# Will this change to a Trainium2 kernel pass its check?

The kernel runs 3 model parts in a row (starcoder3, gmlpb, pe) on the 8 cores of one Trainium2 chip. It is written with Tile and Bass and kept as a source tree under src/, which a build step joins into one file. The check builds it, runs it in the instruction-level simulator with the race detector on, and compares the outputs with a reference. The source before the change passes.

## The change

~~~diff
--- a/src/gmlp/order.py
+++ b/src/gmlp/order.py
@@ -8,25 +8,22 @@
     for b in (0, 1):
         enter.norm_in(s, b, x, ready)
         fill(s, 11 - 2 * b)
-        if b == 0:
-            eplan.load(s, ("w_k", "w_q", "w_v", "w_o", "w_up"), [s.m["wu_over"]])
-        else:
+        if b:
             down.own(s, 0, range(4, 5), s.down_ring, s.act)
         enter.turn(s, b, ring)
         enter.seed(s, b, big)
         fill(s, 2)
         enter.project(s, b, big)
         if b == 0:
-            plan.load_win(s, 1, 1, (0, 1), [s.m["sv"], (s.pe, s.pe.n)])
+            win0_over = (s.pe, s.pe.n)
         else:
-            eplan.load(s, ("w_down",), [s.m["sv"]])
             down.send_rows(s, 0, [s.m["sv"]])
         fill(s, 20)
         gate.mix(s, b, big)
         if b == 0:
-            plan.load_win(s, 1, 1, (2, 3), [s.m["gate"]])
-            plan.load_win(s, 1, 0, range(4), ())
+            eplan.load(s, ("w_k", "w_q", "w_v"), [s.m["gate"], win0_over])
             eplan.load_bias(s)
+            plan.load_wout(s, 1, 1, [s.m["wu_over"]])
             down.settle(s)
             down.send(s, 0, 4, 1, after=s.m["gate"])
         gate.seed(s, b, big, x, ready)
@@ -43,7 +40,10 @@
             down.send(s, 1)
         x = out
     gate.send(s, ready)
-    s.sp.wait(s.m["all1", 0])
+    eplan.load(s, ("w_o",), [s.m["all1", 0]])
+    for j in (4, 5):
+        down.load(s, j)
+    eplan.load(s, ("w_up", "w_down"), ())
     eplan.load_scale(s, s.els, "ls_a", None)
     eplan.load_scale(s, s.elm, "ls_m", None)
     s.m["block1_over"] = [(s.pe, s.pe.n), (s.dve, s.dve.n), (s.act, s.act.n)]
--- a/src/gmlp/plan.py
+++ b/src/gmlp/plan.py
@@ -2,8 +2,8 @@
 from src.common.plan import region
 from src.gmlp.config import N
 def place(s):
-    s.win = [region(s, "E").take(f"win{b}", [128, 2, 4, 1536]) for b in (0, 1)]
-    places = [[("C", 6144), ("C", 12288)], [("E", 24576), ("F", 15360)]]
+    s.win = [region(s, x).take(f"win{b}", [128, 2, 4, 1536]) for b, x in enumerate("EF")]
+    places = [[("C", 6144), ("C", 12288)], [("E", 24576), ("A", 15360)]]
     s.wout = [[region(s, *x).take(f"wout{b}_{h}", [128, 6, 512]) for h, x in enumerate(p)] for b, p in enumerate(places)]
     d = region(s, "D")
     s.wpos_raw = d.take("wpos_raw", [128, 4, 512])
@@ -23,8 +23,8 @@
     assert d.at_ <= d.first + 24 * 1024
     s.bin_rows, s.bout_rows = [s.rows_a, s.rows_c], [s.rows_a[96:97, :512], s.rows_a[96:97, 512:]]
 def load_first(s, after):
-    load_win(s, 0, 1, range(4), ())
-    load_win(s, 0, 0, range(4), after)
+    load_win(s, 0, 1)
+    load_win(s, 0, 0, after)
     load_wout(s, 1, 0)
 def load_wout(s, b, h, after=()):
     mark = s.stream.load(s.wout[b][h], rows(s.ins[N + f"w_out{b}"])[:, 6 * h : 6 * h + 6], after)
@@ -41,11 +41,9 @@
     s.m["gsbs"] = []
     for b in (0, 1):
         s.m["gsbs"] += [st.load(s.gs[b], ins[N + f"g_s{b}"].partition_broadcast(128)), st.load(s.bs[b], ins[N + f"b_s{b}"].partition_broadcast(128))]
-def load_win(s, b, side, ks, after):
-    s.sp.wait(*after)
+def load_win(s, b, side, after=()):
     w = rows(s.ins[N + f"w_in{b}"])[:, :, 1536 * side : 1536 * side + 1536]
-    for k in ks:
-        s.m.setdefault(("win", b, side), []).append(s.stream.load(s.win[b][:, side, k : k + 1], w[:, k : k + 1]))
+    s.m["win", b, side] = s.stream.slices(s.win[b][:, side], w, 2, after)
 def load_wpos1(s):
     s.m["wpos", 1] = s.stream.load(s.wpos_raw, rows(s.ins[N + "w_pos1"]), s.m["pos_turned", 0])
 def load_bias1(s):
--- a/src/pe/plan.py
+++ b/src/pe/plan.py
@@ -4,15 +4,15 @@
 from src.common.plan import region
 from src.pe.config import N, T, D, TILES
 def place(s):
-    f, a, c, d = region(s, "E"), region(s, "A"), region(s, "C", 6144), region(s, "D")
-    s.ew = {n: a.take("e" + n, [128, k, m]) for n, k, m in (("w_k", 8, 128), ("w_q", 8, 128), ("w_v", 8, 128), ("w_o", 8, 128), ("w_up", 8, 512), ("w_down", 4, D))}
+    f, a, c, d, e = region(s, "F"), region(s, "A", 21504), region(s, "C", 6144), region(s, "D"), region(s, "E")
+    s.ew = {n: e.take("e" + n, [128, k, m]) for n, k, m in (("w_k", 8, 128), ("w_q", 8, 128), ("w_v", 8, 128), ("w_o", 8, 128), ("w_up", 8, 512), ("w_down", 4, D))}
     s.all1 = c.take("all1", [128, 4, 512])
     s.emixall = c.take("emixall", [128, 8, T])
     s.els = c.take("els", [128, 128])
-    under = lambda x, name, shape, dtype=F32: region(s, "E", x).take(name, shape, dtype)
+    under = lambda x, name, shape, dtype=F32: region(s, "F", x).take(name, shape, dtype)
     at = a.at_ - a.first
     s.etmp = Ring([region(s, "A", at + 3072 * i).take(f"etmp{i}", [128, 2, T], F32) for i in range(2)])
-    s.ehT, s.eh2 = a.take("ehT", [128, 8, T]), a.take("eh2", [128, 8, T])
+    s.ehT, s.eh2, s.elm = a.take("ehT", [128, 8, T]), a.take("eh2", [128, 8, T]), a.take("elm", [48, D])
     s.erows = under(f.at_ - f.first, "erows", [2, 2, T], BF)
     s.eq, s.ek, s.evT = (f.take(n, [128, T]) for n in ("eq", "ek", "evT"))
     s.ev = f.take("ev", [128, TILES, 128])
@@ -28,7 +28,6 @@
     assert f.at_ - f.first <= 24 * 1024
     s.ejunk = region(s, "F", 24 * 1024 + 1792).take("ejunk", [128, 128])
     s.epart, s.egot, s.y2 = d.take("epart", [128, TILES, D]), d.take("egot", [128, TILES, D]), d.take("y2", [48, D])
-    s.elm = region(s, "F", 21504).take("elm", [48, D])
     s.ebo = region(s, "F", 24 * 1024 + 1536).take("ebo", [1, 128])
     s.all2 = [s.nc.dram_tensor(f"all2_{h}", [T, 512], s.y2.dtype) for h in range(2)]
     s.out1 = s.nc.dram_tensor("out1", [2, 512, 256], s.y2.dtype)
--- a/src/star/down.py
+++ b/src/star/down.py
@@ -8,7 +8,8 @@
     b = region(s, "B")
     s.wd = [b.take(f"wd{j}", [128, 6, 512]) for j in range(6)]
     s.bd80 = region(s, "F", 15360).take("bd80", [80, D])
-    s.part = [region(s, "F", 5120 * (j % SLOTS)).take(f"part{j}", [128, TILES, 512]) for j in range(6)]
+    s.part = [region(s, "C").take("part0", [128, TILES, 512])]
+    s.part += [region(s, "A", 5120 * (j % SLOTS)).take(f"part{j}", [128, TILES, 512]) for j in range(1, 6)]
     s.got = [region(s, "G", s.xown_byte + 4096).take("got0", [128, TILES, 512])]
     s.got += [region(s, x, at).take(f"got{j}", [128, TILES, 512]) for j, x, at in ((1, "B", 0), (2, "B", 6144), (3, "D", 24576), (4, "B", 12288), (5, "D", 14336))]
     s.y0 = region(s, "C").take("y0", [80, D])
@@ -35,7 +36,7 @@
         last = pe.e.matmul(ps, lhsT=s.hid[:, k, t * 128 : (t + 1) * 128], rhs=s.wd[j][:, k], start=k == 0, stop=k == 5)
     done = pe.mark(last)
     def empty():
-        over = (s.m["attention_over"], s.m["part_sent", j - SLOTS] if j >= SLOTS else None)
+        over = (s.m["attention_over"], s.m["part_sent", j - SLOTS] if j > SLOTS else None)
         clock.wait(done, *over)
         out = s.part[j][:, t]
         mark = clock.mark(clock.e.copy(out, ps) if clock is s.act else clock.e.tensor_copy(out, ps))
@@ -59,7 +60,7 @@
     js, first, rows = slice(j * 512, (j + 1) * 512), 16 * tiles[0], 16 * (tiles[-1] + 1)
     res = s.x2s.rearrange("p R f -> p (R f)")[:rows, js]
     b, ps, mark = fold(s, s.got[j], tiles, rows, s.m["got", j], ring, res, s.m["x2b"])
-    clock.wait(mark)
+    clock.wait(mark, *s.m["part_sent", 0])
     out, src = s.y0[first:rows, js], ps[first:]
     done = clock.mark(clock.e.copy(out, src) if clock is s.act else clock.e.tensor_copy(out, src))
     ring.give(b, done)
--- a/src/star/order.py
+++ b/src/star/order.py
@@ -122,10 +122,11 @@
     s.m["attention_over"] = [(s.pe, s.pe.n), (s.dve, s.dve.n), (s.act, s.act.n), (s.pool, s.pool.n), *s.m["mix_read"]]
     ring = B(2, 3, 4)
     s.down_ring = B(5, 6, 7)
+    norm2.turn(s, 2, s.flip_ring)
     for m in range(6):
         _whole(s, up.block(s, 0, m, ring))
-        if m in (1, 3, 5):
-            norm2.turn(s, 2 + m // 2, s.flip_ring)
+        if m in (1, 4):
+            norm2.turn(s, 3 + m // 3, s.flip_ring)
         if m == 1:
             norm2.normalise(s, 4)
     down.send_residual(s)
@@ -143,11 +144,9 @@
     gplan.load_second(s, [(s.pe, s.pe.n)])
     eplan.load_early(s, [(s.act, s.act.n)])
     down.add_bias(s)
-    for j in (2, 3):
-        down.load(s, j)
-    gplan.load_wout(s, 1, 1, [s.m["x2b"]])
-    for j in (4, 5):
-        down.load(s, j)
+    for side in (1, 0):
+        gplan.load_win(s, 1, side, [s.m["x2b"]])
+    down.load(s, 2)
     for m in range(6):
         _whole(s, up.block(s, 2, m, ring))
         if m == 1:
@@ -166,6 +165,7 @@
     s.sp.wait(*up2_over, *s.m["got", 0])
     gplan.load_wpos1(s)
     gplan.load_bias1(s)
+    down.load(s, 3)
     down.own(s, 0, range(4), s.down_ring, s.act)
 def _whole(s, steps):
     for _ in steps:
~~~

## Review

The diff moves tiles between regions A, C, E and F through region(s, ...) in src/gmlp/plan.py, src/pe/plan.py and src/star/down.py. This grep asks where region is defined and which tiles every file places in each lettered region.

~~~text
$ grep -rnE 'region\(|def region|\.take\(' src
src/pe/mlp.py:7:        b, ps = ring.take(pe)
src/pe/mlp.py:15:        i, tmp = s.etmp.take(dve)
src/pe/mlp.py:29:            b, ps = ring.take(pe)
src/pe/plan.py:7:    f, a, c, d = region(s, "E"), region(s, "A"), region(s, "C", 6144), region(s, "D")
src/pe/plan.py:8:    s.ew = {n: a.take("e" + n, [128, k, m]) for n, k, m in (("w_k", 8, 128), ("w_q", 8, 128), ("w_v", 8, 128), ("w_o", 8, 128), ("w_up", 8, 512), ("w_down", 4, D))}
src/pe/plan.py:9:    s.all1 = c.take("all1", [128, 4, 512])
src/pe/plan.py:10:    s.emixall = c.take("emixall", [128, 8, T])
src/pe/plan.py:11:    s.els = c.take("els", [128, 128])
src/pe/plan.py:12:    under = lambda x, name, shape, dtype=F32: region(s, "E", x).take(name, shape, dtype)
src/pe/plan.py:14:    s.etmp = Ring([region(s, "A", at + 3072 * i).take(f"etmp{i}", [128, 2, T], F32) for i in range(2)])
src/pe/plan.py:15:    s.ehT, s.eh2 = a.take("ehT", [128, 8, T]), a.take("eh2", [128, 8, T])
src/pe/plan.py:17:    s.eq, s.ek, s.evT = (f.take(n, [128, T]) for n in ("eq", "ek", "evT"))
src/pe/plan.py:18:    s.ev = f.take("ev", [128, TILES, 128])
src/pe/plan.py:20:    s.exn = Ring([f.take(f"exn{i}", [128, 512]) for i in range(3)])
src/pe/plan.py:21:    s.epT = Ring([f.take(f"epT{i}", [128, TILES, T]) for i in range(2)])
src/pe/plan.py:24:    s.ehown, s.emix = f.take("ehown", [128, T]), f.take("emix", [128, T])
src/pe/plan.py:25:    s.ex2, s.exown = f.take("ex2", [128, TILES, 128]), f.take("exown", [128, TILES, 128])
src/pe/plan.py:26:    s.ehid, s.ex2s = f.take("ehid", [128, 4, T]), f.take("ex2s", [48, 8, 128])
src/pe/plan.py:27:    s.ehn = Ring([f.take(f"ehn{i}", [128, 128]) for i in range(2)])
src/pe/plan.py:29:    s.ejunk = region(s, "F", 24 * 1024 + 1792).take("ejunk", [128, 128])
src/pe/plan.py:30:    s.epart, s.egot, s.y2 = d.take("epart", [128, TILES, D]), d.take("egot", [128, TILES, D]), d.take("y2", [48, D])
src/pe/plan.py:31:    s.elm = region(s, "F", 21504).take("elm", [48, D])
src/pe/plan.py:32:    s.ebo = region(s, "F", 24 * 1024 + 1536).take("ebo", [1, 128])
src/pe/plan.py:35:    g = region(s, "G", 2304, 4864)
src/pe/plan.py:36:    s.ecos, s.esin = g.take("ecos", [128, T]), g.take("esin", [128, T])
src/pe/plan.py:37:    s.eraw = [g.take(f"eraw{i}", [128, TILES, 32]) for i in range(2)]
src/pe/plan.py:38:    q = region(s, "G", s.xown_byte, s.xown_byte + 4096)
src/pe/plan.py:39:    r = region(s, "G", s.xown_byte + 8192, s.q_byte)
src/pe/plan.py:40:    s.ewide[0] = r.take("ewide0", [128, TILES, 128])
src/pe/plan.py:41:    s.e_rope = [Ring([x.take(f"erope_{n}{i}", [128, T]) for i in range(2)]) for n, x in zip("sab", (q, q, r))]
src/pe/plan.py:42:    s.est, s.egot_st, s.etot = q.take("est", [128, TILES, 2], F32), q.take("egot_st", [128, 8, TILES, 2], F32), q.take("etot", [128, TILES, 2], F32)
src/pe/plan.py:43:    s.egb, s.egw, s.evals = q.take("egb", [128, 8, 2]), q.take("egw", [128, 4, 2], F32), q.take("evals", [128, TILES, 2], F32)
src/pe/plan.py:44:    s.ehilo = q.take("ehilo", [128, TILES, 2, 2])
src/pe/plan.py:45:    s.esmall, s.eln = q.take("esmall", [128, 3, TILES], F32), q.take("eln", [128, TILES, 8], F32)
src/pe/enter.py:19:    banks = [r.take(pe) for r in rings]
src/pe/enter.py:21:        slot, xn = s.exn.take(dve)
src/pe/attend.py:6:    b, ps = ring.take(pe)
src/pe/attend.py:26:    b, ps = ring.take(pe)
src/pe/qkv.py:10:    i, ps = ring.take(pe)
src/pe/qkv.py:25:    slot, q = s.e_rope[0].take(dve)
(153 lines in all)
~~~

The grep stopped at 40 of 153 lines, in src/pe: etmp's place in A comes from a.at_ - a.first, and region's definition was not among them. Following src/pe/plan.py line 4's import from src.common.plan, this grep asks how region sets the offset and what other files place in the letters.

~~~text
$ grep -rnE 'def (region|take|place|slices|load)\(|"(A|C|E|F)"|"EF"|\.first|at_ |SLOTS ?=|TILES.*=|SIZES|\bREGION|Region' src
src/pe/config.py:2:T, D, TILES = 384, 1024, 3
src/pe/plan.py:6:def place(s):
src/pe/plan.py:7:    f, a, c, d = region(s, "E"), region(s, "A"), region(s, "C", 6144), region(s, "D")
src/pe/plan.py:12:    under = lambda x, name, shape, dtype=F32: region(s, "E", x).take(name, shape, dtype)
src/pe/plan.py:13:    at = a.at_ - a.first
src/pe/plan.py:14:    s.etmp = Ring([region(s, "A", at + 3072 * i).take(f"etmp{i}", [128, 2, T], F32) for i in range(2)])
src/pe/plan.py:16:    s.erows = under(f.at_ - f.first, "erows", [2, 2, T], BF)
src/pe/plan.py:19:    s.espread = under(f.at_ - f.first, "espread", [128, 2, T])
src/pe/plan.py:23:    s.ewide = [None, under(f.at_ - f.first, "ewide1", [128, TILES, 128], BF)]
src/pe/plan.py:28:    assert f.at_ - f.first <= 24 * 1024
src/pe/plan.py:29:    s.ejunk = region(s, "F", 24 * 1024 + 1792).take("ejunk", [128, 128])
src/pe/plan.py:31:    s.elm = region(s, "F", 21504).take("elm", [48, D])
src/pe/plan.py:32:    s.ebo = region(s, "F", 24 * 1024 + 1536).take("ebo", [1, 128])
src/pe/plan.py:52:def load(s, names, after):
src/schedule.py:28:def place(s):
src/schedule.py:43:    s.q_byte = g.at_ - g.first
src/common/clock.py:30:    def take(self, clock):
src/common/arena.py:21:class Region:
src/common/arena.py:23:        self.arena, self.first, self.last, self.at_ = arena, first, last, first
src/common/arena.py:24:    def take(self, name, shape, dtype=BF):
src/common/arena.py:29:        self.at_ += (n + 31) // 32 * 32
src/common/arena.py:30:        assert self.at_ <= self.last, (name, self.at_, self.last)
src/common/arena.py:33:        self.at_ = self.first
src/common/banks.py:11:    def take(self, clock):
src/common/stream.py:8:    def load(self, out, in_, after=()):
src/common/stream.py:15:    def slices(self, out, in_, step, after=()):
src/common/consts.py:10:def place(s, region):
src/common/plan.py:1:from src.common.arena import Region
src/common/plan.py:5:    "A": (30, 66),
src/common/plan.py:7:    "C": (102, 120),
src/common/plan.py:9:    "E": (150, 180),
src/common/plan.py:10:    "F": (180, 206),
src/common/plan.py:12:def region(s, span, first=0, last=None):
src/common/plan.py:14:    return Region(s.arena, a * KB + first, a * KB + last if last else b * KB)
src/common/vectors.py:9:def place(s, region):
src/common/vectors.py:12:def load(s):
src/build.py:158:def load(name):
src/build.py:181:    def place(name):
src/gmlp/plan.py:4:def place(s):
src/gmlp/plan.py:5:    s.win = [region(s, "E").take(f"win{b}", [128, 2, 4, 1536]) for b in (0, 1)]
(66 lines in all)
~~~

Region is built at src/common/plan.py line 14 and stores first with the offset in it at src/common/arena.py line 23; the letters' bounds were partly printed, and of the other files' tiles only gmlp's win was. Read next is all of src/common/plan.py: which kilobyte spans does region use?

~~~text
$ cat -n src/common/plan.py | sed -n '1,20p'
1	from src.common.arena import Region
2	from src.common.kit import KB
3	SPANS = {
4	    "G": (0, 30),
5	    "A": (30, 66),
6	    "B": (66, 102),
7	    "C": (102, 120),
8	    "D": (120, 150),
9	    "E": (150, 180),
10	    "F": (180, 206),
11	}
12	def region(s, span, first=0, last=None):
13	    a, b = SPANS[span]
14	    return Region(s.arena, a * KB + first, a * KB + last if last else b * KB)
~~~

The spans are in kilobytes, A from 30 to 66, and first is added to a span's base, so at in src/pe/plan.py becomes 0 and etmp0, etmp1 land at the start of A, where the diff puts part3 and part4. Where does src/pe/order.py use etmp, and in what order?

~~~text
$ cat -n src/pe/order.py | sed -n '1,75p'
1	from src.common import consts
2	from src.common.kit import ACT
3	from src.pe import attend, enter, mlp, out, plan, qkv
4	from src.star import down
5	from src.star.order import fill
6	def run(s):
7	    B = s.banks.ring
8	    own = lambda j, ring: down.own(s, j, range(5), ring, s.act)
9	    consts.build_late(s)
10	    s.preload(ACT.Exp)
11	    qkv.tables(s, B(1, 2))
12	    own(1, s.down_ring)
13	    fill(s, 26)
14	    enter.own_columns(s, s.pid["pool"])
15	    plan.store_y1(s)
16	    down.settle(s)
17	    down.send(s, 2, after=s.m["all1", 0])
18	    down.send(s, 3)
19	    enter.normalise(s, [B(i) for i in (1, 2, 3, 4)])
20	    own(2, s.down_ring)
21	    down.send_rows(s, 1)
22	    big, small = B(1, 2), B(3, 4)
23	    sr, tr, mr = B(0, 2), B(3, 4), B(1)
24	    k, q = qkv.block(s, "w_k", big), qkv.block(s, "w_q", big)
25	    qkv.evacuate(s, "w_k", k, big, small)
26	    v = qkv.block(s, "w_v", big)
27	    qkv.evacuate(s, "w_q", q, big, small)
28	    qkv.evacuate(s, "w_v", v, big, small)
29	    for u in range(9):
30	        if u < 6:
31	            attend.scores(s, u, sr)
32	            attend.start(s, u, sr)
33	            fill(s, 3 if u else 5)
34	        if 1 <= u < 7:
35	            attend.finish(s, u - 1)
36	        if u == 1:
37	            qkv.turn_v(s, small)
38	        if u == 6:
39	            down.settle(s)
40	            down.send(s, 4)
41	        if u in (5, 8):
42	            attend.product(s, (u - 5) // 3, mr)
43	        if u == 7:
44	            fill(s, 4)
45	        if 2 <= u < 8:
46	            attend.turn(s, u - 2, tr)
47	    attend.send(s)
48	    s.preload(ACT.Gelu_apprx_tanh)
49	    own_ring, out_ring = B(0, 1), B(2, 3)
50	    own(3, own_ring)
51	    fill(s, 12)
52	    out.weight_sums(s, B(4))
53	    for t in range(3):
54	        out.tile(s, t, out_ring)
55	    out.send_stats(s)
56	    fill(s, 3)
57	    out.send_x2(s, B(4))
58	    own(4, own_ring)
59	    fill(s, 99)
60	    down.settle(s)
61	    down.send(s, 5)
62	    out.statistics(s, [B(3), B(4)])
63	    down.send_rows(s, 2, [s.m["eh2"]])
64	    mlp.up(s, B(1, 2, 3, 4))
65	    out.send_residual(s)
66	    own(5, own_ring)
67	    down.send_rows(s, 3)
68	    mlp.down(s, B(4, 5, 6, 7))
69	    mlp.own(s, B(1, 2))
~~~

mlp.up at line 64 comes after the sends of part4 (line 40) and part5 (line 61). Open hazards: etmp over part3 and part4, win1 over bd80, A and F leftovers, part0 over y0, the wd3 to wd5 loads. How does src/star/down.py fill, send and fence the parts?

~~~text
$ cat -n src/star/down.py | sed -n '1,80p'
1	from src.common.fold import fold
2	from src.common.kit import ALU, rows
3	from src.common.plan import region
4	from src.star.config import N, CHUNKS, TILES, D
5	SLOTS = 3
6	ROWS = ((0, 1), (1, 2), (3, 2), (5, 1))
7	def place(s):
8	    b = region(s, "B")
9	    s.wd = [b.take(f"wd{j}", [128, 6, 512]) for j in range(6)]
10	    s.bd80 = region(s, "F", 15360).take("bd80", [80, D])
11	    s.part = [region(s, "F", 5120 * (j % SLOTS)).take(f"part{j}", [128, TILES, 512]) for j in range(6)]
12	    s.got = [region(s, "G", s.xown_byte + 4096).take("got0", [128, TILES, 512])]
13	    s.got += [region(s, x, at).take(f"got{j}", [128, TILES, 512]) for j, x, at in ((1, "B", 0), (2, "B", 6144), (3, "D", 24576), (4, "B", 12288), (5, "D", 14336))]
14	    s.y0 = region(s, "C").take("y0", [80, D])
15	    s.all0 = [s.nc.dram_tensor(f"all0_{r}", [2 * n, 640, 256], s.y0.dtype) for r, (_, n) in enumerate(ROWS)]
16	def load(s, j, after=()):
17	    s.m["wd", j] = s.stream.load(s.wd[j], rows(s.ins[N + "w_down"])[:, :, 512 * j : 512 * j + 512], after)
18	def load_bias(s, after):
19	    s.m["bd80"] = s.stream.load(s.bd80, s.ins[N + "b_down"].partition_broadcast(80), after)
20	def send_residual(s):
21	    s.m["x2s"] = s.exchange.scatter("x2", s.x2s, s.x2, "R (S p) i f -> S (i p) R f", [s.m["x2", t] for t in range(TILES)])
22	    s.m["residual_sent"] = s.exchange.read
23	def add_bias(s):
24	    x = s.x2s.rearrange("p R f -> p (R f)")
25	    s.dve.wait(s.m["x2s"], s.m["bd80"])
26	    s.m["x2b"] = s.dve.mark(s.dve.e.tensor_tensor(x, x, s.bd80, ALU.add))
27	def partial(s, j, t, ring, clock):
28	    pe = s.pe
29	    c = next(i for i, (f, n) in enumerate(CHUNKS) if f <= t < f + n)
30	    b, ps = ring.take(pe)
31	    pe.wait(s.m["hid", c], s.m["wd", j])
32	    for k in range(6):
33	        if k:
34	            yield
35	        last = pe.e.matmul(ps, lhsT=s.hid[:, k, t * 128 : (t + 1) * 128], rhs=s.wd[j][:, k], start=k == 0, stop=k == 5)
36	    done = pe.mark(last)
37	    def empty():
38	        over = (s.m["attention_over"], s.m["part_sent", j - SLOTS] if j >= SLOTS else None)
39	        clock.wait(done, *over)
40	        out = s.part[j][:, t]
41	        mark = clock.mark(clock.e.copy(out, ps) if clock is s.act else clock.e.tensor_copy(out, ps))
42	        ring.give(b, mark)
43	        s.m["partial", j, t] = mark
44	    s.unsettled = empty
45	    yield
46	def settle(s):
47	    empty, s.unsettled = s.unsettled, None
48	    if empty:
49	        empty()
50	def send(s, j, t0=0, n=TILES, after=None):
51	    marks = [s.m["partial", j, t] for t in range(t0, t0 + n)]
52	    if (j, t0) == (0, 0):
53	        marks.append(s.exchange.signal("free", [s.m["residual_sent"], *s.m["h_read"]]))
54	    tiles = slice(t0, t0 + n)
55	    mark = s.exchange.scatter(f"dn{j}_{t0}", s.got[j][:, tiles], s.part[j][:, tiles], "R (S p) i f -> S (R p) i f", [*marks, after])
56	    s.m.setdefault(("got", j), []).append(mark)
57	    s.m.setdefault(("part_sent", j), []).append(s.exchange.read)
58	def own(s, j, tiles, ring, clock):
59	    js, first, rows = slice(j * 512, (j + 1) * 512), 16 * tiles[0], 16 * (tiles[-1] + 1)
60	    res = s.x2s.rearrange("p R f -> p (R f)")[:rows, js]
61	    b, ps, mark = fold(s, s.got[j], tiles, rows, s.m["got", j], ring, res, s.m["x2b"])
62	    clock.wait(mark)
63	    out, src = s.y0[first:rows, js], ps[first:]
64	    done = clock.mark(clock.e.copy(out, src) if clock is s.act else clock.e.tensor_copy(out, src))
65	    ring.give(b, done)
66	    s.m["folded", j, tiles[0]] = mark
67	    s.m["y0", j] = [*s.m.get(("y0", j), []), done]
68	def send_rows(s, r, after=()):
69	    f, w = ROWS[r]
70	    out = s.all0[r][:, :, :].rearrange("c (i s p) f -> s i p c f", s=8, p=16)
71	    ready = [*(m for j in range(f, f + w) for m in s.m["y0", j]), *after]
72	    s.m["all0", r] = s.exchange.to_root(f"y0_{r}", lambda rank: [(out[rank], s.y0[:, f * 512 : (f + w) * 512])], ready)
~~~

Lines 31-57 answer it: parts are filled behind attention_over and, for j >= SLOTS, part_sent, and scatter reads them into got, exchange.read being the send's mark; SLOTS is 3, so part3 is at A 0 and part4 at A 5120. From pe/order.py line 64: what does mlp.up wait for before writing etmp?

~~~text
$ cat -n src/pe/mlp.py | sed -n '1,62p'
1	from src.common.fold import fold_halves
2	from src.common.kit import ALU, ACT
3	from src.pe.config import T, TILES
4	def up(s, ring):
5	    pe, act, dve, blocks = s.pe, s.act, s.dve, []
6	    for m in range(4):
7	        b, ps = ring.take(pe)
8	        pe.wait(s.m["e", "w_up"], s.m["eh2"])
9	        for k in range(8):
10	            last = pe.e.matmul(ps[:, :T], lhsT=s.ew["w_up"][:, k, m * 128 : (m + 1) * 128], rhs=s.eh2[:, k], start=k == 0, stop=k == 7)
11	        blocks.append((b, ps[:, :T], pe.mark(last)))
12	    rstd, shift = s.espread[:, 0], s.espread[:, 1]
13	    dve.wait(*s.m["spread"], s.m["egw"])
14	    for m, (b, ps, done) in enumerate(blocks):
15	        i, tmp = s.etmp.take(dve)
16	        dve.wait(done)
17	        x = dve.mark(dve.e.tensor_tensor(tmp[:, 0], ps, rstd, ALU.mult))
18	        ring.give(b, x)
19	        dve.wait(x)
20	        x = dve.mark(dve.e.scalar_tensor_tensor(tmp[:, 1], shift, s.egw[:, m, 0:1], tmp[:, 0], ALU.mult, ALU.add))
21	        act.wait(x)
22	        mark = act.mark(act.e.activation(s.ehid[:, m], tmp[:, 1], ACT.Gelu_apprx_tanh, bias=s.egw[:, m, 1:2], scale=1.0))
23	        s.etmp.give(i, mark)
24	    s.m["ehid"] = mark
25	def down(s, ring):
26	    pe, marks = s.pe, []
27	    for j in range(2):
28	        for t in range(TILES):
29	            b, ps = ring.take(pe)
30	            pe.wait(s.m["e", "w_down"], s.m["ehid"])
31	            for k in range(4):
32	                last = pe.e.matmul(ps, lhsT=s.ehid[:, k, t * 128 : (t + 1) * 128], rhs=s.ew["w_down"][:, k, j * 512 : (j + 1) * 512], start=k == 0, stop=k == 3)
33	            done = pe.mark(last)
34	            clock = s.dve if t % 2 else s.act
35	            clock.wait(done, *s.m["block1_over"])
36	            out = s.epart[:, t, j * 512 : (j + 1) * 512]
37	            mark = clock.mark(clock.e.copy(out, ps) if clock is s.act else clock.e.tensor_copy(out, ps))
38	            ring.give(b, mark)
39	            marks.append(mark)
40	        s.m["egot", j] = s.exchange.scatter(f"edn{j}", s.egot[:, :, j * 512 : (j + 1) * 512], s.epart[:, :, j * 512 : (j + 1) * 512], "R (S p) i f -> S (R p) i f", marks)
41	def own(s, ring):
42	    dve = s.dve
43	    bias = (s.c["ones"][96:97, :48], s.rows_c[96:97, :], s.m["ebd"])
44	    b, ps, mark = fold_halves(s, s.egot, range(TILES), 512, [s.m["egot", 0], s.m["egot", 1]], ring, bias)
45	    dve.wait(mark, s.m["els_m"], s.m["ex2s"])
46	    for j in range(2):
47	        js = slice(512 * j, 512 * j + 512)
48	        m = dve.mark(dve.e.tensor_tensor(s.y2[:, js], ps[64 * j : 64 * j + 48, :], s.elm[:, js], ALU.mult))
49	        dve.wait(m)
50	        mark = dve.mark(dve.e.tensor_tensor(s.y2[:, js], s.y2[:, js], s.ex2s.rearrange("p R f -> p (R f)")[:, js], ALU.add))
51	        out = s.all2[j][:, :].rearrange("(i s p) f -> s i p f", s=8, p=16)
52	        s.m["all2", j] = s.exchange.to_root(f"y2_{j}", lambda rank: [(out[rank], s.y2[:, js])], [mark])
53	    ring.give(b, m)
~~~

DVE writes etmp after waits at lines 13 and 16, on spread, egw and matmuls that wait for eh2; no part_sent is named there. Which lines of src/common/exchange or nearby set exchange.read, scatter and signal, and which in src/pe/out.py set eh2 and spread?

~~~text
$ grep -rnE 'exchange\.read\b|self\.read\b|def (scatter|signal|to_root|gather|everyone|broadcast|spread)\b|"eh2"|"spread"|"egw"|"mix_read"|"attention_over"|"part_sent"|"win"|"h_read"' src
src/pe/mlp.py:8:        pe.wait(s.m["e", "w_up"], s.m["eh2"])
src/pe/mlp.py:13:    dve.wait(*s.m["spread"], s.m["egw"])
src/pe/order.py:63:    down.send_rows(s, 2, [s.m["eh2"]])
src/pe/plan.py:15:    s.ehT, s.eh2 = a.take("ehT", [128, 8, T]), a.take("eh2", [128, 8, T])
src/pe/plan.py:43:    s.egb, s.egw, s.evals = q.take("egb", [128, 8, 2]), q.take("egw", [128, 4, 2], F32), q.take("evals", [128, TILES, 2], F32)
src/pe/out.py:39:    s.m["eh2"] = s.exchange.gather("eh", s.eh2, s.ehown, "R p t -> S p R t", [mark])
src/pe/out.py:54:    s.m["egw"] = dve.mark(dve.e.tensor_tensor(s.egw[:, :, 1], s.egw[:, :, 1], s.vec_cols[:, u : u + 4], ALU.add))
src/pe/out.py:61:    s.m["spread"] = norm.spread(s, vals, s.ehilo, s.erows, s.espread, rings)
src/common/norm.py:48:def spread(s, vals, hilo, rows, out, rings):
src/common/exchange.py:20:        self.last[i] = self.read = lane.expect(self.pool.e.remote_dma_broadcast_local_sem_inc)
src/common/exchange.py:22:    def signal(self, name, after=()):
src/common/exchange.py:29:    def gather(self, name, out, in_, pattern, after=(), **sizes):
src/common/exchange.py:31:    def scatter(self, name, out, in_, pattern, after=(), **sizes):
src/common/exchange.py:33:    def to_root(self, name, parts_of, after=()):
src/common/exchange.py:62:        self.last[i] = self.read = lane.expect(most)
src/gmlp/pos.py:12:        clock.wait(done, s.m["residual_sent"], s.m["h_read"], s.m["folded", 0, 0] if b else None)
src/gmlp/gate.py:31:    s.m["mixed_free"] = [s.exchange.read]
src/gmlp/plan.py:48:        s.m.setdefault(("win", b, side), []).append(s.stream.load(s.win[b][:, side, k : k + 1], w[:, k : k + 1]))
src/gmlp/enter.py:44:            pe.wait(s.m["ghT"], s.m["win", b, side])
src/gmlp/enter.py:66:    s.m["v_sent"] = s.exchange.read
src/star/down.py:22:    s.m["residual_sent"] = s.exchange.read
src/star/down.py:38:        over = (s.m["attention_over"], s.m["part_sent", j - SLOTS] if j >= SLOTS else None)
src/star/down.py:53:        marks.append(s.exchange.signal("free", [s.m["residual_sent"], *s.m["h_read"]]))
src/star/down.py:57:    s.m.setdefault(("part_sent", j), []).append(s.exchange.read)
src/star/norm2.py:38:    s.m["h_read"] = [*s.m.get("h_read", []), s.exchange.read]
src/star/order.py:122:    s.m["attention_over"] = [(s.pe, s.pe.n), (s.dve, s.dve.n), (s.act, s.act.n), (s.pool, s.pool.n), *s.m["mix_read"]]
src/star/order.py:136:    s.sp.wait(s.m["h2", 4], *s.m["attention_over"], *(s.m["acc", 1, j] for j in range(3)), s.m["vT", 1], s.m["kv_read", 1])
src/star/attend.py:13:    s.m["mix_read"] = []
src/star/attend.py:62:    s.m["mix_read"].append(s.exchange.read)
src/star/qkv.py:70:    s.m["kv_read", p] = s.exchange.read
~~~

The exchange's lines are in src/common/exchange.py: read is a lane mark set at lines 20 and 62, eh2 is a gather at src/pe/out.py line 39, spread comes from line 61. Read next is the exchange: does a later transfer or a wait for eh2 order the earlier reads of part3 and part4?

~~~text
$ cat -n src/common/exchange.py | sed -n '1,72p'
1	from concourse.replica_groups import CoreAddress, get_dma_mask_from_physical, logical_to_physical_core_id
2	from src.common.clock import Count
3	LANES = 6
4	ROOT_TOTAL = 96
5	class Exchange:
6	    def __init__(self, tc, pool):
7	        self.tc, self.pool, self.n = tc, pool, 0
8	        self.lanes = [Count(tc, f"sent{i}") for i in range(LANES)]
9	        self.last = [None] * LANES
10	    def _lane(self):
11	        i = self.n % LANES
12	        self.n += 1
13	        self.pool.wait(self.last[i])
14	        return i, self.lanes[i]
15	    def _send(self, name, out, in_, after, sizes, **form):
16	        arrived = Count(self.tc, "x_" + name)
17	        i, lane = self._lane()
18	        self.pool.wait(*after)
19	        self.pool.e.remote_dma_broadcast_einops(out, in_, arrived.sem, lane.sem, sizes=sizes or None, **form)
20	        self.last[i] = self.read = lane.expect(self.pool.e.remote_dma_broadcast_local_sem_inc)
21	        return arrived.expect(16)
22	    def signal(self, name, after=()):
23	        arrived = Count(self.tc, "x_" + name)
24	        i, lane = self._lane()
25	        self.pool.wait(*after)
26	        ins = self.pool.e.remote_sem_update_broadcast(arrived.sem, lane.sem).ins
27	        self.last[i] = lane.expect(ins.local_sem_inc())
28	        return arrived.expect(ins.remote_sem_inc())
29	    def gather(self, name, out, in_, pattern, after=(), **sizes):
30	        return self._send(name, out, in_, after, sizes, repeat=pattern)
31	    def scatter(self, name, out, in_, pattern, after=(), **sizes):
32	        return self._send(name, out, in_, after, sizes, rearrange=pattern)
33	    def to_root(self, name, parts_of, after=()):
34	        n = len(parts_of(0))
35	        return self._direct(name, lambda rank: [(0, out, in_) for out, in_ in parts_of(rank)], 16 * n, ROOT_TOTAL * n, after, True)
36	    def to_group(self, name, parts_of, after=()):
37	        near = lambda rank: [(4 * (rank // 4) + r, out, in_) for out, in_ in parts_of(rank) for r in range(4)]
38	        n = 16 * len(near(0))
39	        return self._direct(name, near, n, n, after, False)
40	    def _direct(self, name, sends_of, most, total, after, to_root):
41	        arrived = Count(self.tc, "x_" + name)
42	        i, lane = self._lane()
43	        local, arrivals = {}, [0] * 8
44	        for arm in self.pool.e.switch_core_id():
45	            for count, n in after:
46	                self.pool.e.wait_ge(count.sem, n)
47	            rank, base = arm.logical % 8, arm.logical - arm.logical % 8
48	            engines = 0
49	            for to, out, in_ in sends_of(rank):
50	                phys = logical_to_physical_core_id(base + to, arm.node_id_4)
51	                peer, mask = CoreAddress.from_physical(phys), get_dma_mask_from_physical(arm.pa.phys, phys)
52	                self.pool.e.remote_dma(out, in_, arrived.sem, lane.sem, peer.pnc, peer.rid, mask)
53	                engines += mask.bit_count()
54	                if rank not in local:
55	                    arrivals[to] += mask.bit_count()
56	            local[rank] = engines
57	            if engines < most:
58	                self.pool.e.nop().then_inc(lane.sem, most - engines)
59	            if to_root and rank:
60	                self.pool.e.nop().then_inc(arrived.sem, total)
61	        assert all(a == total or not a for a in arrivals), arrivals
62	        self.last[i] = self.read = lane.expect(most)
63	        return arrived.expect(total)
~~~

They show that Pool waits, before a send, for the send six earlier on that lane (lines 10-14, LANES 6). So the number of sends between part4 and the eh gather decides. From the eh2 hit at src/pe/out.py line 39: which sends and waits lie between, and on what do spread and egw depend?

~~~text
$ cat -n src/pe/out.py | sed -n '1,66p'
1	from src.common import norm
2	from src.common.banks import half
3	from src.common.kit import ALU, ACT
4	from src.pe.config import N, T, D, TILES
5	def tile(s, t, ring):
6	    pe, dve, act = s.pe, s.dve, s.act
7	    b, ps = ring.take(pe)
8	    o = ps[:, :128]
9	    pe.wait(s.m["ebo"], s.m["e", "w_o"])
10	    pe.e.matmul(o, lhsT=s.c["ones"][0:1, :], rhs=s.ebo, start=True, stop=False)
11	    pe.wait(s.m["emixall"])
12	    for k in range(8):
13	        last = pe.e.matmul(o, lhsT=s.emixall[:, k, t * 128 : (t + 1) * 128], rhs=s.ew["w_o"][:, k], start=False, stop=k == 7)
14	    done = pe.mark(last)
15	    slot, d = s.ehn.take(dve)
16	    dve.wait(done, s.m["els_a"], s.m["exown"])
17	    m = dve.mark(dve.e.tensor_tensor(d, o, s.els, ALU.mult))
18	    ring.give(b, m)
19	    dve.wait(m)
20	    x2 = dve.mark(dve.e.scalar_tensor_tensor(s.ex2[:, t], d, 1.0, s.exown[:, t], ALU.mult, ALU.add, accum_out=s.est[:, t, 0:1]))
21	    s.ehn.give(slot, x2)
22	    act.wait(x2, s.m.get(("ex2", t - 1)))
23	    s.m["ex2", t] = act.mark(act.e.activation(s.ejunk, s.ex2[:, t], ACT.Square, accum_out=s.est[:, t, 1:2]))
24	def send_stats(s):
25	    s.m["est"] = s.exchange.gather("est", s.egot_st, s.est, "R p i t -> S p R i t", [s.m["ex2", t] for t in range(TILES)])
26	def send_residual(s):
27	    s.m["ex2s"] = s.exchange.scatter("ex2", s.ex2s, s.ex2, "R (S p) i f -> S (i p) R f", [s.m["ex2", t] for t in range(TILES)])
28	def send_x2(s, ring):
29	    pe, c = s.pe, s.vec_at[N + "g_m"]
30	    b, ps = ring.take(pe)
31	    pe.wait(*(s.m["ex2", t] for t in range(TILES)))
32	    for t in range(TILES):
33	        last = pe.e.transpose(half(ps)[:, t * 128 : (t + 1) * 128], s.ex2[:, t], s.c["ident"])
34	    done = pe.mark(last)
35	    s.dve.wait(done)
36	    gain = s.vec_cols[:, c : c + 8][:, s.ds(s.pid["dve"], 1)]
37	    mark = s.dve.mark(s.dve.e.tensor_scalar(s.ehown, half(ps)[:, :T], gain, None, ALU.mult))
38	    ring.give(b, mark)
39	    s.m["eh2"] = s.exchange.gather("eh", s.eh2, s.ehown, "R p t -> S p R t", [mark])
40	def weight_sums(s, ring):
41	    pe, dve, g = s.pe, s.dve, s.vec_at[N + "g_m"]
42	    both = s.vec_cols[:, g : g + 16].rearrange("p (v k) -> p k v", v=2)
43	    ready = dve.mark(dve.e.tensor_copy(s.egb, both))
44	    b, ps = ring.take(pe)
45	    pe.wait(ready, s.m["e", "w_up"])
46	    for m in range(4):
47	        for k in range(8):
48	            last = pe.e.matmul(ps[:, 2 * m : 2 * m + 2], lhsT=s.ew["w_up"][:, k, m * 128 : (m + 1) * 128], rhs=s.egb[:, k], start=k == 0, stop=k == 7)
49	    done = pe.mark(last)
50	    dve.wait(done)
51	    dve.wait(dve.mark(dve.e.tensor_copy(s.egw, ps[:, :8].rearrange("p (m v) -> p m v", m=4))))
52	    ring.give(b, (dve, dve.n))
53	    u = s.vec_at[N + "b_up"]
54	    s.m["egw"] = dve.mark(dve.e.tensor_tensor(s.egw[:, :, 1], s.egw[:, :, 1], s.vec_cols[:, u : u + 4], ALU.add))
55	def statistics(s, rings):
56	    dve = s.dve
57	    norm.finish(s, s.egot_st, s.etot, s.esmall, TILES, D, s.m["est"])
58	    mean, rstd, vals = s.etot[:, :, 0], s.esmall[:, 1], s.evals
59	    dve.e.tensor_copy(vals[:, :, 0], rstd)
60	    dve.wait(dve.mark(dve.e.scalar_tensor_tensor(vals[:, :, 1], mean, -1.0, rstd, ALU.mult, ALU.mult)))
61	    s.m["spread"] = norm.spread(s, vals, s.ehilo, s.erows, s.espread, rings)
~~~

Between dn4 and eh stand attend.send and the est gather; no line read waits for part_sent 4 before etmp; own(4) comes after send_x2, and spread rests on est. The transfer, issued at src/common/exchange.py line 19, is counted by the semaphores arrived and lane. What do the docs say of queue order and the race detector?

~~~text
$ grep -rnE '[Rr]ace detect|happens.before|FIFO|in.order|same (queue|ring)|data race|remote_dma_broadcast' docs
(library or docs, not printed)
~~~

These hits did not settle queue order: docs/trainium-docs/engines/05-dma-engines.md line 131 begins on SP and ACT rings, while a Pool page names collectives.md for the remote broadcast used by src/common/exchange.py. Does the collectives page say whether one transfer's completion covers earlier reads on its queue?

~~~text
$ grep -rnE '(remote|broadcast|lane|local_sem|source|transfer).*(race detector|FIFO|order|earlier|previous)|HWDGE ordering|[Rr]ace detector|SWDGE.*order' docs/trainium-docs/collectives.md
(library or docs, not printed)
~~~

The collectives page did not answer it: that pattern pointed to line 343, on benchmark figures. The deciding question stays, from src/common/exchange.py line 19: part4's broadcast may be unfinished when DVE writes etmp1. Do library lines say how the race detector orders transfers of one queue?

~~~text
$ grep -rnE '([Rr]ace.{0,60}(queue|DMA|dma|ring|order))|((same|one) (DMA )?(queue|ring).{0,60}(order|complet))|(local_sem.{0,80}(read|source|sent|complet|done))|(reuse|overwrit).{0,40}(source|in_)|happens.before' lib/concourse
(library or docs, not printed)
~~~

The grep did not show how the race detector orders one queue's transfers. Question for the check: does the unfenced overlap of etmp1 and part4 fire, with attend.send's length and the older tenants of A and F unread?

## Verdict

1. The change moves part1 to part5 into A, win1 into F and the ew weights into E; a now starts at A 21504.
2. region adds first to the base and Region.first keeps it (src/common/plan.py 14, arena.py 23), so a.at_ - a.first is 0, formerly 24576. etmp0 takes A 0-3072 and etmp1 3072-6144. part4, at 5120 * (4 % 3) = 5120, runs to 10240: etmp1 shares 5120-6144.
3. Previously the parts lay in F, apart from etmp. Now dn4 (pe/order.py 40) reads part4, and DVE writes etmp in mlp.up (line 64) after spread, egw and the matmuls behind eh2 (mlp.py 8-18). None of these waits names part_sent 4.
4. Lanes cover a send six back (exchange.py 10-14). After dn4 come attend.send, est and eh, so eh likely does not cover dn4. own(4) waits for local arrivals, not for dn4's reads toward other cores; every own call gained a part_sent 0 wait.
5. part0 under y0: the part_sent 0 wait closes own(0, range(4)); tile 4 starts at byte 4096, beyond those columns. win1 over bd80: x2b closes it (down.py 26).
6. Still open: the older tenants of A and F, the wd3 to wd5 loads, attend.send's count and queue order in the detector. The etmp1 overlap weighs most: likely a data race.

Forecast: data race.

## The check

~~~text
tile_stack_starcoder3_gmlpb_pe.py: 39 modules, 1849 lines
E   concourse.bass_interp.WorkerRaceCondition: Worker process crashed during simulation: 2 (exit code 1), 3 (exit code 1), 4 (exit code 1), 5 (exit code 1), 6 (exit code 1), 7 (exit code 1), 8 (exit code 1)
E   Worker 2 raised bass_rust.RaceCondition: Single-core race (core 1)
E   WRITE(timed_kernel/etmp1_249) without proper synchronization with prior op READ(timed_kernel/part4_205) that updates sent4 to 96, but this WRITE only waited on sent4 >= 80. The prior op reads the source of core 1's remote-DMA group 56: 8 of 8 directions arrived; core 1 semaphore 158: arrival value 2, this WRITE is ordered after 16; core 5 semaphore 158: arrival value 6, this WRITE is ordered after 0; core 2 semaphore 158: arrival value 6, this WRITE is ordered after 0; core 3 semaphore 158: arrival value 8, this WRITE is ordered after 0; core 6 semaphore 158: arrival value 8, this WRITE is ordered after 0; core 7 semaphore 158: arrival value 8, this WRITE is ordered after 0; core 0 semaphore 158: arrival value 8, this WRITE is ordered after 0; core 4 semaphore 158: arrival value 8, this WRITE is ordered after 0 (semaphore values counted in increments since the start of the program).
E   Prior Instruction I-24031 :  PL RemoteDMABroadcastHostgenTriggerAnt wait:S[act]>=184 out=[dt.bfloat16@timed_kernel/got4_211_set:[[2560, 128], [1, 2560]]] in=[dt.bfloat16@timed_kernel/part4_205_set:[[2560, 128], [1, 2560]]] contiguous_bytes=5120 remote_sem=158 remote_sem_name=x_dn4_0 local_sem_update=SyncUpdate(sync_type='semaphore', id=120, ant_name='sent4', update_mode='sem-add-imm', update_value=16, update_reg=None) src_stride_d=4194304 src_stride_i=262144 src_stride_j=0 dst_stride_s=4194304 dst_stride_i=262144 dst_stride_j=0 dim_i=16 dim_j=1 dst_shared=False cce=0 cce_dtype=0 replica_group_size=8 port_peer_only=False  layer=timed_kernel
E   Current Instruction I-27592 : DVE TensorScalarPtr wait:S[dve]>=347 out=[dt.float32@timed_kernel/etmp1_249_set+384:[[768, 128], [1, 384]]] in=[dt.float32@timed_kernel/espread_258_set+384:[[768, 128], [1, 384]], dt.float32@timed_kernel/egw_303_set+2:[[8, 128], [1, 1]], dt.float32@timed_kernel/etmp1_249_set:[[768, 128], [1, 384]]] op0=AluOpType.mult reverse0=False op1=AluOpType.add reverse1=False apply_transpose=False is_tensor_scalar_addr=False is_scalar_tensor_tensor=True is_tensor_tensor_scan=False negate_second_output=False  update:S[dve]++1 layer=timed_kernel
E   Prior READ AP: PhysicalAccessPattern(ap=[[2560, 16], [1, 2560]], offset=0, dtype=dt.bfloat16, dynamic_ap_info=None, memref='timed_kernel/part4_205', memsetref='timed_kernel/part4_205_set', shape_register=None, bass_ap=None)
E   Current WRITE AP: PhysicalAccessPattern(ap=[[768, 128], [1, 384]], offset=384, dtype=dt.float32, dynamic_ap_info=None, memref='timed_kernel/etmp1_249', memsetref='timed_kernel/etmp1_249_set', shape_register=None, bass_ap=None)
E   Shadow view of prior READ:1610
E   Shadow view of current WRITE:2276
E   Prior Instruction Traceback:
E     File "test_sim_stack_starcoder3_gmlpb_pe.py", line 1161, in test_tile_stack_starcoder3_gmlpb_pe
E       _rtest()
E     File "test_sim_stack_starcoder3_gmlpb_pe.py", line 867, in test_tile_stack_starcoder3_gmlpb_pe
E       _ret = tile_stack_starcoder3_gmlpb_pe_kernel(tc, ins, outs)
E     File "src/main.py:16, in tile_stack_starcoder3_gmlpb_pe_kernel
E       schedule__run(tc, {k: whole(v) for k, v in ins.items()}, [whole(o) for o in outs])
E     File "src/schedule.py:24, in schedule__run
E       pe_order__run(s)
E     File "src/pe/order.py:40, in pe_order__run
E       star_down__send(s, 4)
E     File "src/star/down.py:56, in star_down__send
E       mark = s.exchange.scatter(f"dn{j}_{t0}", s.got[j][:, tiles], s.part[j][:, tiles], "R (S p) i f -> S (R p) i f", [*marks, after])
E     File "src/common/exchange.py:32, in scatter
E       return self._send(name, out, in_, after, sizes, rearrange=pattern)
E     File "src/common/exchange.py:19, in _send
E       self.pool.e.remote_dma_broadcast_einops(out, in_, arrived.sem, lane.sem, sizes=sizes or None, **form)
E     File "concourse/bass.py", line 830, in remote_dma_broadcast_einops
E   Current Instruction Traceback:
E     File "test_sim_stack_starcoder3_gmlpb_pe.py", line 1161, in test_tile_stack_starcoder3_gmlpb_pe
E       _rtest()
E     File "test_sim_stack_starcoder3_gmlpb_pe.py", line 867, in test_tile_stack_starcoder3_gmlpb_pe
E       _ret = tile_stack_starcoder3_gmlpb_pe_kernel(tc, ins, outs)
E     File "src/main.py:16, in tile_stack_starcoder3_gmlpb_pe_kernel
E       schedule__run(tc, {k: whole(v) for k, v in ins.items()}, [whole(o) for o in outs])
E     File "src/schedule.py:24, in schedule__run
E       pe_order__run(s)
E     File "src/pe/order.py:64, in pe_order__run
E       pe_mlp__up(s, B(1, 2, 3, 4))
E     File "src/pe/mlp.py:20, in pe_mlp__up
E       x = dve.mark(dve.e.scalar_tensor_tensor(tmp[:, 1], shift, s.egw[:, m, 0:1], tmp[:, 0], common_kit__ALU.mult, common_kit__ALU.add))
E   caused by RuntimeError: in instruction I-27592: OpDebugInfo(OpDebugInfoData { op_name: None, tensorizer_id: None, filename: Some("tile_stack_starcoder3_gmlpb_pe.py"), lineno: Some(1555), bass_funcname: Some("pe_mlp__up"), kernel_name: Some("test_tile_stack_starcoder3_gmlpb_pe:timed_kernel"), 
E   (The other workers' errors are in this exception's `raised`, and on stderr.)
1 failed
~~~

## Finding the cause

The check answered the question: etmp1's DVE write (src/pe/mlp.py line 20) was ordered after sent4 >= 80, while dn4's read of part4 raises sent4 to 96. The former place of etmp was over ehT's bytes. Which lines read or write ehT, elm and etmp, so that the same overlap at A 21504 can be judged?

~~~text
$ grep -rnE 'ehT|etmp|\belm\b|at = a\.at_' src
src/pe/mlp.py:15:        i, tmp = s.etmp.take(dve)
src/pe/mlp.py:23:        s.etmp.give(i, mark)
src/pe/mlp.py:48:        m = dve.mark(dve.e.tensor_tensor(s.y2[:, js], ps[64 * j : 64 * j + 48, :], s.elm[:, js], ALU.mult))
src/pe/plan.py:13:    at = a.at_ - a.first
src/pe/plan.py:14:    s.etmp = Ring([region(s, "A", at + 3072 * i).take(f"etmp{i}", [128, 2, T], F32) for i in range(2)])
src/pe/plan.py:15:    s.ehT, s.eh2, s.elm = a.take("ehT", [128, 8, T]), a.take("eh2", [128, 8, T]), a.take("elm", [48, D])
src/pe/enter.py:29:    s.m["ehT"] = [None] * 8
src/pe/enter.py:34:            out, src, g, b = s.ehT[:, kk], half(banks[k][1])[:, :384], col(s, N + "g_a", kk), col(s, N + "b_a", kk)
src/pe/enter.py:36:            s.m["ehT"][kk] = e.mark(ins)
src/pe/enter.py:37:        rings[k].give(banks[k][0], s.m["ehT"][k + 4])
src/pe/qkv.py:13:        pe.wait(s.m["ehT"][k])
src/pe/qkv.py:14:        last = pe.e.matmul(ps[:, :T], lhsT=s.ew[name][:, k], rhs=s.ehT[:, k], start=k == 0, stop=k == 7)
src/gmlp/order.py:48:    eplan.load_scale(s, s.elm, "ls_m", None)
~~~

ehT is written in src/pe/enter.py and read by the PE matmuls of src/pe/qkv.py line 14, all issued before mlp.up's PE matmuls, on whose mark the DVE write waits. Read next is src/pe/plan.py: is at used beyond line 14, and do the takes after it still follow at A 21504?

~~~text
$ cat -n src/pe/plan.py | sed -n '1,70p'
1	from src.common import softmax
2	from src.common.clock import Ring
3	from src.common.kit import BF, F32, rows
4	from src.common.plan import region
5	from src.pe.config import N, T, D, TILES
6	def place(s):
7	    f, a, c, d, e = region(s, "F"), region(s, "A", 21504), region(s, "C", 6144), region(s, "D"), region(s, "E")
8	    s.ew = {n: e.take("e" + n, [128, k, m]) for n, k, m in (("w_k", 8, 128), ("w_q", 8, 128), ("w_v", 8, 128), ("w_o", 8, 128), ("w_up", 8, 512), ("w_down", 4, D))}
9	    s.all1 = c.take("all1", [128, 4, 512])
10	    s.emixall = c.take("emixall", [128, 8, T])
11	    s.els = c.take("els", [128, 128])
12	    under = lambda x, name, shape, dtype=F32: region(s, "F", x).take(name, shape, dtype)
13	    at = a.at_ - a.first
14	    s.etmp = Ring([region(s, "A", at + 3072 * i).take(f"etmp{i}", [128, 2, T], F32) for i in range(2)])
15	    s.ehT, s.eh2, s.elm = a.take("ehT", [128, 8, T]), a.take("eh2", [128, 8, T]), a.take("elm", [48, D])
16	    s.erows = under(f.at_ - f.first, "erows", [2, 2, T], BF)
17	    s.eq, s.ek, s.evT = (f.take(n, [128, T]) for n in ("eq", "ek", "evT"))
18	    s.ev = f.take("ev", [128, TILES, 128])
19	    s.espread = under(f.at_ - f.first, "espread", [128, 2, T])
20	    s.exn = Ring([f.take(f"exn{i}", [128, 512]) for i in range(3)])
21	    s.epT = Ring([f.take(f"epT{i}", [128, TILES, T]) for i in range(2)])
22	    s.e_soft = softmax.rings(f, "esm", T)
23	    s.ewide = [None, under(f.at_ - f.first, "ewide1", [128, TILES, 128], BF)]
24	    s.ehown, s.emix = f.take("ehown", [128, T]), f.take("emix", [128, T])
25	    s.ex2, s.exown = f.take("ex2", [128, TILES, 128]), f.take("exown", [128, TILES, 128])
26	    s.ehid, s.ex2s = f.take("ehid", [128, 4, T]), f.take("ex2s", [48, 8, 128])
27	    s.ehn = Ring([f.take(f"ehn{i}", [128, 128]) for i in range(2)])
28	    assert f.at_ - f.first <= 24 * 1024
29	    s.ejunk = region(s, "F", 24 * 1024 + 1792).take("ejunk", [128, 128])
30	    s.epart, s.egot, s.y2 = d.take("epart", [128, TILES, D]), d.take("egot", [128, TILES, D]), d.take("y2", [48, D])
31	    s.ebo = region(s, "F", 24 * 1024 + 1536).take("ebo", [1, 128])
32	    s.all2 = [s.nc.dram_tensor(f"all2_{h}", [T, 512], s.y2.dtype) for h in range(2)]
33	    s.out1 = s.nc.dram_tensor("out1", [2, 512, 256], s.y2.dtype)
34	    g = region(s, "G", 2304, 4864)
35	    s.ecos, s.esin = g.take("ecos", [128, T]), g.take("esin", [128, T])
36	    s.eraw = [g.take(f"eraw{i}", [128, TILES, 32]) for i in range(2)]
37	    q = region(s, "G", s.xown_byte, s.xown_byte + 4096)
38	    r = region(s, "G", s.xown_byte + 8192, s.q_byte)
39	    s.ewide[0] = r.take("ewide0", [128, TILES, 128])
40	    s.e_rope = [Ring([x.take(f"erope_{n}{i}", [128, T]) for i in range(2)]) for n, x in zip("sab", (q, q, r))]
41	    s.est, s.egot_st, s.etot = q.take("est", [128, TILES, 2], F32), q.take("egot_st", [128, 8, TILES, 2], F32), q.take("etot", [128, TILES, 2], F32)
42	    s.egb, s.egw, s.evals = q.take("egb", [128, 8, 2]), q.take("egw", [128, 4, 2], F32), q.take("evals", [128, TILES, 2], F32)
43	    s.ehilo = q.take("ehilo", [128, TILES, 2, 2])
44	    s.esmall, s.eln = q.take("esmall", [128, 3, TILES], F32), q.take("eln", [128, TILES, 8], F32)
45	def load_early(s, after):
46	    st, ins = s.stream, s.ins
47	    s.m["etab"] = [st.load(r, ins[N + n].rearrange("(p t) w -> p t w", p=128), after) for n, r in zip(("cos", "sin"), s.eraw)]
48	    s.m["ebo"] = st.load(s.ebo, ins[N + "b_o"].unsqueeze(0))
49	def load_bias(s):
50	    s.m["ebd"] = s.stream.load(s.rows_c[96:97, :], s.ins[N + "b_down"].unsqueeze(0))
51	def load(s, names, after):
52	    s.sp.wait(*after)
53	    for n in names:
54	        s.m["e", n] = s.stream.load(s.ew[n], rows(s.ins[N + n]))
55	def load_scale(s, out, name, after):
56	    s.m["e" + name] = s.stream.load(out, s.ins[N + name].partition_broadcast(out.shape[0]), [after])
57	def store_y1(s):
58	    ready = [s.m["all1", 0], s.m["all1", 3]]
59	    for c in range(2):
60	        s.m["out1"] = s.stream.load(s.out1[c].rearrange("(i p) f -> p i f", p=128), s.all1[:, :, 256 * c : 256 * c + 256], ready)
~~~

Line 14 uses at and no other printed line of src/pe/plan.py does; ehT starts at A 21504, where a begins. Question for the run: with at counted from the start of A, so that etmp again lies over ehT's dead bytes, does the race with part4 vanish, and does any later access now lack an order?

The message names DVE's write of etmp1 (src/pe/mlp.py line 20) against the read of part4 by dn4 (src/pe/order.py line 40): the write waited for sent4 >= 80, while dn4 brings it to 96. The change takes ew from E instead of a and starts a at A 21504, an offset that Region.first includes, so at = a.at_ - a.first on src/pe/plan.py line 13 fell from 24576 to 0. etmp1 then took A 3072 to 6144, while the diff's src/star/down.py puts part4 at 5120 to 10240. No part_sent 4 wait stands before mlp.up. Before, etmp lay on ehT's bytes, which PE has finished reading when its mlp.up mark arrives. The patch below counts the offset from the base of A.

~~~diff
--- a/src/pe/plan.py
+++ b/src/pe/plan.py
@@ -10,7 +10,7 @@
     s.emixall = c.take("emixall", [128, 8, T])
     s.els = c.take("els", [128, 128])
     under = lambda x, name, shape, dtype=F32: region(s, "F", x).take(name, shape, dtype)
-    at = a.at_ - a.first
+    at = a.at_ - region(s, "A").first
     s.etmp = Ring([region(s, "A", at + 3072 * i).take(f"etmp{i}", [128, 2, T], F32) for i in range(2)])
     s.ehT, s.eh2, s.elm = a.take("ehT", [128, 8, T]), a.take("eh2", [128, 8, T]), a.take("elm", [48, D])
     s.erows = under(f.at_ - f.first, "erows", [2, 2, T], BF)
~~~

The check likely passes: etmp occupies A 21504 to 27648, over ehT and below eh2, apart from every part and wout1_1. The PE mark in mlp.up orders its DVE writes after the reads of ehT. A race elsewhere that the first one hid remains possible.

~~~text
tile_stack_starcoder3_gmlpb_pe.py: 39 modules, 1849 lines
Relative error of output 0 in the simulator: 5.228e-03
Relative error of output 1 in the simulator: 7.930e-03
Relative error of output 2 in the simulator: 8.590e-03
1 passed
~~~

## Why

The change takes ew from E and starts region a in src/pe/plan.py at A 21504. Region.first includes that offset, so a.at_ - a.first gave 0 and etmp1 took A 3072 to 6144, while src/star/down.py puts part4 at A 5120 to 10240. The first run reported a RaceCondition on core 1: DVE's write of etmp1 (src/pe/mlp.py line 20) had waited on sent4 >= 80, while dn4's read of part4 brings sent4 to 96. Counting at from the base of A put etmp back over ehT, and the check passed. That edit also took etmp off part1 and part3, so the runs do not isolate those overlaps. In these runs, etmp over ehT, with PE's mark in mlp.up ahead of DVE's writes, held before and after; etmp1 over part4, without a wait for sent4 to reach 96, failed.

Read before the verdict: src/common/plan.py:1-20, src/pe/order.py:1-75, src/star/down.py:1-80, src/pe/mlp.py:1-62, src/common/exchange.py:1-72, src/pe/out.py:1-66.
